# Will this change to a Trainium2 kernel pass its check?

The kernel runs 3 model parts in a row (swinl, vae, smol135) on the 8 cores of one Trainium2 chip. It is written with Tile and Bass and kept as a source tree under src/, which a build step joins into one file. The check builds it, runs it in the instruction-level simulator with the race detector on, and compares the outputs with a reference. The source before the change passes.

## The change

~~~diff
--- a/src/common/consts.py
+++ b/src/common/consts.py
@@ -1,48 +1,55 @@
 from src.common.dt import ALU, BF
-from src.common.stream import issue, landed
-VECTORS = [
-    ("swinl_g_a", 6), ("swinl_b_a", 6), ("swinl_b_q", 3), ("swinl_b_k", 3), ("swinl_g_m", 6), ("swinl_b_m", 6),
-    ("swinl_b_up", 24), ("vae_g_r1", 4), ("vae_b_r1", 4), ("vae_b_c1c", 4), ("vae_time", 4), ("vae_g_r2", 4),
-    ("vae_b_r2", 4), ("vae_b_c2c", 4), ("vae_g_at", 4), ("vae_b_at", 4), ("vae_b_q", 4), ("vae_b_k", 4), ("vae_b_v", 4),
-    ("smol135_g_a", 5), ("smol135_g_m", 5),
+from src.common.stream import landed, ring
+EARLY = [("swinl_g_a", 6), ("swinl_b_a", 6), ("swinl_b_q", 3), ("swinl_b_k", 3)]
+LATE = [
+    ("swinl_g_m", 6), ("swinl_b_m", 6), ("swinl_b_up", 24), ("vae_g_r1", 4), ("vae_b_r1", 4), ("vae_b_c1c", 4), ("vae_time", 4),
+    ("vae_g_r2", 4), ("vae_b_r2", 4), ("vae_b_c2c", 4), ("vae_g_at", 4), ("vae_b_at", 4), ("vae_b_q", 4), ("vae_b_v", 4),
+    ("smol135_g_a", 5), ("smol135_g_m", 5), ("smol135_cos", 1), ("smol135_sin", 1),
 ]
-LOADS = len(VECTORS) + 2
-ROWS = sum(n for _, n in VECTORS)
-LANDED = (14, 16 * LOADS)
-ROW_OF, at = {}, 0
-for name_, n_ in VECTORS:
-    ROW_OF[name_], at = at, at + n_
+L_EARLY = (14, 16 * len(EARLY))
+L_LATE = (14, L_EARLY[1] + 16 * (len(LATE) + 2))
+ROWS = [sum(n for _, n in part) for part in (EARLY, LATE)]
+COLUMN, at_ = {}, 0
+for name_, n_ in EARLY + LATE:
+    COLUMN[name_], at_ = at_, at_ + n_
 def vec(k, name, i=0, n=1):
-    return k.t["vecs"][:, ROW_OF[name] + i : ROW_OF[name] + i + n]
+    return k.t["vecs"][:, COLUMN[name] + i : COLUMN[name] + i + n]
+def loads(k, part):
+    tag, rows, out, row = (L_EARLY, L_LATE)[part], k.t[f"vecrows{part}"], [], 0
+    wait = [(ring(k, L_EARLY[0]), L_EARLY[1])] if part else []
+    for name, n in (EARLY, LATE)[part]:
+        src = k.ins[name]
+        flat = src[:, :].rearrange("o c -> (o c)") if len(src.shape) == 2 else src[:]
+        size = flat.shape[0]
+        if size == 32:
+            out.append((tag, rows[row : row + 1, :].rearrange("o (q c) -> o q c", q=4), flat.rearrange("(o q c) -> o q c", o=1, q=1).to_broadcast([1, 4, 32])))
+        else:
+            full = size // 128
+            out.append((tag, rows[row : row + full, :], flat[: 128 * full].rearrange("(r c) -> r c", c=128), *wait))
+            if full < n:
+                out.append((tag, rows[row + full : row + n, : size - 128 * full], flat[128 * full :].rearrange("(r c) -> r c", r=1)))
+        row, wait = row + n, []
+    return out
 def make(k):
     t, pool, done = k.t, k.pool, k.sem("consts")
-    loads = []
-    for name, n in VECTORS:
-        flat = k.ins[name][:, :].rearrange("o c -> (o c)") if name == "vae_time" else k.ins[name][:]
-        full, row = flat.shape[0] // 128, ROW_OF[name]
-        loads.append((LANDED, t["vecrows"][row : row + full, :], flat[: 128 * full].rearrange("(r c) -> r c", c=128)))
-        if full < n:
-            rest = flat.shape[0] - 128 * full
-            loads.append((LANDED, t["vecrows"][row + full : row + n, :rest], flat[128 * full :].rearrange("(r c) -> r c", r=1)))
-    assert len(loads) == LOADS
-    k.dve.memset(t["vecrows"], 0.0).then_inc(k.sem("consts.clear"), 1)
-    k.act.wait_ge(k.sem("consts.clear"), 1)
-    issue(k, loads, k.act)
     steps = k.sem("consts.steps")
-    pool.memset(t["mhalf"], -0.5).then_inc(done, 1)
     pool.memset(t["ident"], 0.0).then_inc(steps, 1)
     pool.memset(t["flip"], 0.0).then_inc(steps, 1)
     pool.memset(t["ones"], 1.0)
+    pool.memset(t["mhalf"], -0.5).then_inc(done, 1)
     pool.wait_ge(steps, 1)
     pool.affine_select(t["ident"], t["ident"], [[-1, 128]], ALU.not_equal, 1.0, base=0, channel_multiplier=1).then_inc(done, 1)
     pool.wait_ge(steps, 2)
     flip = t["flip"].rearrange("p (j u) -> p j u", j=4)
     pool.affine_select(flip, flip, [[-32, 4], [1, 32]], ALU.not_equal, 1.0, base=-31, channel_multiplier=1).then_inc(done, 1)
-def transpose_vectors(k, bank):
+def clear(k):
+    k.dve.memset(k.t["vecrows1"], 0.0).then_inc(k.sem("consts.clear"), 1)
+def turn(k, part, bank):
+    rows, first = ROWS[part], part * ROWS[0]
     k.pe.wait_ge(k.sem("consts"), 2)
-    k.pe.wait_ge(*landed(k, LANDED))
-    out = k.bank16[bank][:, :ROWS]
-    k.pe.transpose(out, k.t["vecrows"][:ROWS, :], k.t["ident"][:ROWS, :ROWS]).then_inc(k.sem("vecs"), 1)
-    k.dve.wait_ge(k.sem("vecs"), 1)
-    k.dve.tensor_copy(k.t["vecs"][:, :ROWS], out).then_inc(k.sem("vecs"), 1)
+    k.pe.wait_ge(*landed(k, (L_EARLY, L_LATE)[part]))
+    out = k.bank16[bank][:, :rows]
+    k.pe.transpose(out, k.t[f"vecrows{part}"][:rows, :], k.t["ident"][:rows, :rows]).then_inc(k.sem("vecs"), 1)
+    k.dve.wait_ge(k.sem("vecs"), 2 * part + 1)
+    k.dve.tensor_copy(k.t["vecs"][:, first : first + rows], out).then_inc(k.sem("vecs"), 1)
 
--- a/src/schedule.py
+++ b/src/schedule.py
@@ -10,27 +10,32 @@
 from src.vae import attend, conv, hand, query, vout
 from src.vae import loads as vae_loads
 def load(k):
+    stream.issue(k, [*consts.loads(k, 0), *swinl_loads.value_bias(k)], k.act)
     swinl_loads.inputs(k)
-    stream.issue(k, swinl_loads.rows(k), k.act)
-    stream.issue(k, vae_loads.rows(k), k.act)
-    stream.issue(k, smol_loads.angles(k), k.act)
     stream.issue(k, swinl_loads.attention(k))
     swinl_loads.own_rows(k)
-    stream.issue(k, swinl_loads.mlp(k))
+    consts.clear(k)
+    small = [*consts.loads(k, 1), *swinl_loads.rows(k), *vae_loads.rows(k)]
+    k.sp.wait_ge(k.sem("consts.clear"), 1)
+    for i, one in enumerate(swinl_loads.mlp(k)):
+        stream.issue(k, [one, *small[6 * i : 6 * i + 6]])
     stream.issue(k, vae_loads.all_of(k))
-    stream.issue(k, smol_loads.cache(k))
-    stream.issue(k, smol_loads.weights(k))
+    stream.issue(k, smol_loads.cache(k, "k"))
+    stream.issue(k, smol_loads.attention(k, (k.sem("gn2.in"), 16)))
+    stream.issue(k, smol_loads.cache(k, "v"))
+    stream.issue(k, smol_loads.mlp(k, (k.sem("x2r.in"), 16)))
 def swinl(k):
     consts.make(k)
     qkv.prepare(k)
     hand.prepare(k)
     prep.constants(k)
-    consts.transpose_vectors(k, 7)
+    consts.turn(k, 0, 7)
     ln1.run(k)
     qkv.first(k)
     attn.run(k)
     mixx.send(k, "attn.mixed")
     hand.pads(k)
+    consts.turn(k, 1, 3)
     wo.run(k)
     ln2.run(k)
     up.run(k)
@@ -43,8 +48,8 @@
     hand.exchange_edges(k)
     down.matmuls(k, 0, 1, 8, 24)
     down.evacuate(k, 0, 1)
+    hand.edges(k)
     out.send(k, stage0, 0)
-    hand.edges(k)
     down.matmuls(k, 1, 0, 0, 12)
     conv.first_norm(k)
     down.matmuls(k, 1, 0, 12, 18)
@@ -54,12 +59,12 @@
     down.evacuate(k, 1, 0)
     down.matmuls(k, 1, 1, 0, 24)
     down.evacuate(k, 1, 1)
-    out.send(k, stage0, 1)
     query.turn_weights(k)
     prep.rotation(k)
     for chunk in range(3):
         prep.turn_keys(k, chunk, chunk % 2, (k.sem("kT.dve"), 4))
     conv.second_norm(k)
+    out.send(k, stage0, 1)
     conv.second(k)
     conv.residual(k)
     for chunk in range(3, 9):
--- a/src/smol135/config.py
+++ b/src/smol135/config.py
@@ -9,7 +9,6 @@
 FAR = 2.0 ** 100
 BLOCKS = 66
 L_K, L_V, L_QK, L_WV, L_O, L_GU, L_DN = (6, 64), (7, 48), (8, 80), (9, 48), (10, 48), (11, 80), (12, 32)
-L_ROWS = (15, 192)
 B_X, B_MS, B_QK, B_ROT, B_S = 4, 5, 6, (0, 1), 7
 B_MX, B_MB, B_MIX, B_SUM, B_NEW = 4, 5, 2, 3, 6
 B_MT, B_O, B_MS2, B_GU, B_DN, B_OUT = 0, 1, 4, 5, (6, 7), (2, 3)
--- a/src/smol135/loads.py
+++ b/src/smol135/loads.py
@@ -5,30 +5,24 @@
         (tag, out[:, :4], in_[:512].rearrange("(k p) m -> p k m", p=128), *waits),
         (tag, out[:64, 4], in_[512:]),
     ]
-def cache(k):
-    loads = []
-    for tag, name, old in ((c.L_K, "k", 48), (c.L_V, "v", 32)):
-        past = k.ins[f"smol135_{name}_past"][:, :, :, :].rearrange("b j (p n) e -> p (b j) (n e)", p=128)
-        waits = (ring(k, tag[0]), old), (k.sem("up.pe"), 24)
-        loads.append((tag, k.t[f"smol.{name}c"].rearrange("p q n e -> p q (n e)"), past, *waits))
-    return loads
-def weights(k):
-    t, ins = k.t, k.ins
-    w = lambda name: ins[f"smol135_{name}"][:, :]
-    old = lambda slot: (ring(k, slot), 16)
+def cache(k, name):
+    tag, old = (c.L_K, 48) if name == "k" else (c.L_V, 32)
+    past = k.ins[f"smol135_{name}_past"][:, :, :, :].rearrange("b j (p n) e -> p (b j) (n e)", p=128)
+    out = k.t[f"smol.{name}c"].rearrange("p q n e -> p q (n e)")
+    return [(tag, out, past, (ring(k, tag[0]), old), (k.sem("up.pe"), 24))]
+def attention(k, *waits):
+    t, w, old = k.t, lambda name: k.ins[f"smol135_{name}"][:, :], lambda slot: (ring(k, slot), 16)
     return [
-        *split(c.L_QK, t["smol.w_qk"][:, :, : c.DIM], w("w_q"), old(8), (k.sem("down.pe"), 4)),
+        *split(c.L_QK, t["smol.w_qk"][:, :, : c.DIM], w("w_q"), old(8), (k.sem("down.pe"), 4), *waits),
         *split(c.L_QK, t["smol.w_qk"][:, :, c.DIM :], w("w_k")),
         *split(c.L_WV, t["smol.w_v"], w("w_v"), old(9)),
         *split(c.L_O, t["smol.w_o"], w("w_o"), old(10)),
-        *split(c.L_GU, t["smol.w_gu"][:, :, : 2 * c.HID], w("w_gate"), old(11)),
+    ]
+def mlp(k, *waits):
+    t, w, old = k.t, lambda name: k.ins[f"smol135_{name}"][:, :], lambda slot: (ring(k, slot), 16)
+    return [
+        *split(c.L_GU, t["smol.w_gu"][:, :, : 2 * c.HID], w("w_gate"), old(11), *waits),
         *split(c.L_GU, t["smol.w_gu"][:, :, 2 * c.HID :], w("w_up")),
         (c.L_DN, t["smol.w_dn"][: c.HID], w("w_down").rearrange("(k p) m -> p k m", p=c.HID), old(12)),
     ]
-def angles(k):
-    t, ins = k.t, k.ins
-    return [
-        (c.L_ROWS, t["smol.angle"][32 * q : 32 * q + 32, i : i + 1], ins[f"smol135_{n}"][:, :].rearrange("o c -> c o"))
-        for q in range(4) for i, n in enumerate(("cos", "sin"))
-    ]
 
--- a/src/smol135/plan.py
+++ b/src/smol135/plan.py
@@ -54,7 +54,7 @@
         ("smol.y2", [576], BF, "sffn", "end"),
     ),
     *stack(
-        203680,
+        203936,
         ("smol.onesf", [128], F32, "start", "end"),
         ("smol.maskL", [128], BF, "start", "scores"),
         ("smol.maskR", [18], BF, "start", "scores"),
@@ -62,7 +62,6 @@
         ("smol.sel", [16], F32, "start", "end"),
         ("smol.i2", [64], BF, "start", "sqkv"),
         ("smol.rot", [64], BF, "start", "sqkv"),
-        ("smol.angle", [2], BF, "start", "sqkv"),
         ("smol.sign", [1], F32, "start", "sqkv"),
         ("smol.cosin", [2], F32, "start", "sqkv"),
         ("smol.xo", [5, 2], BF, "start", "sqkv"),
--- a/src/smol135/prep.py
+++ b/src/smol135/prep.py
@@ -1,3 +1,4 @@
+from src.common.consts import vec
 from src.common.dt import ALU
 from src.common.stream import landed
 from src.smol135 import config as c
@@ -37,10 +38,9 @@
     ident, i2, rot, cosin = t["ident"], t["smol.i2"], t["smol.rot"], t["smol.cosin"]
     k.dve.wait_ge(k.sem("consts"), 3)
     k.dve.wait_ge(k.sem("smol.consts"), 7)
-    k.dve.wait_ge(*landed(k, c.L_ROWS))
     k.dve.tensor_tensor(i2, ident[:, :64], ident[:, 64:], ALU.add).then_inc(s, 1)
-    k.dve.tensor_copy(cosin[:, 0:1], t["smol.angle"][:, 0:1]).then_inc(s, 1)
-    k.dve.tensor_tensor(cosin[:, 1:2], t["smol.angle"][:, 1:2], t["smol.sign"], ALU.mult).then_inc(s, 1)
+    k.dve.tensor_copy(cosin[:, 0:1], vec(k, "smol135_cos")).then_inc(s, 1)
+    k.dve.tensor_tensor(cosin[:, 1:2], vec(k, "smol135_sin"), t["smol.sign"], ALU.mult).then_inc(s, 1)
     k.dve.wait_ge(s, 3)
     k.dve.tensor_scalar(rot, i2, cosin[:, 0:1], None, ALU.mult).then_inc(s, 1)
     k.dve.wait_ge(s, 4)
--- a/src/swinl/attn.py
+++ b/src/swinl/attn.py
@@ -14,7 +14,6 @@
     pe_program(k)
     dve_program(k)
     act_program(k)
-    pool_program(k)
 def scores(k, i):
     g, b = divmod(i, c.BLOCKS)
     t, out = k.t, k.bank[c.B_S[i % RING_S]][:, : c.WIN]
@@ -95,6 +94,12 @@
             q = s // 2 - 1
             k.dve.wait_ge(k.sem("attn.exp"), 2 * q + 2)
             k.dve.reciprocal(rin[:, 2 * q : 2 * q + 2], total[:, 2 * q : 2 * q + 2]).then_inc(k.sem("attn.rin"), 1)
+        if s % 2 and 3 <= s <= c.TILES + 1:
+            q = (s - 3) // 2
+            k.dve.wait_ge(k.sem("attn.rin"), q + 1)
+            for i in (2 * q, 2 * q + 1):
+                tile = k.t["swinl.p"][:, i % RING_P]
+                k.dve.tensor_scalar(tile, tile, rin[:, i : i + 1], None, ALU.mult).then_inc(k.sem("attn.scaled"), 1)
         q = (s - LAG - 2) // 2
         if s % 2 == 0 and 0 <= q < PAIRS and q % 5 not in ON_ACT:
             copy(k, q, k.dve)
@@ -132,9 +137,4 @@
 def mix_copy(k, g):
     k.act.wait_ge(k.sem("attn.mix"), g + 1)
     k.act.copy(k.t["swinl.mixT"][:, g], k.bank[c.B_MIX[g % 2]][:, : c.WIN]).then_inc(k.sem("attn.mixed"), 1)
-def pool_program(k):
-    p, rin = k.t["swinl.p"], k.t["swinl.rin"]
-    for i in range(c.TILES):
-        k.pool.wait_ge(k.sem("attn.rin"), i // 2 + 1)
-        k.pool.tensor_scalar(p[:, i % RING_P], p[:, i % RING_P], rin[:, i : i + 1], None, ALU.mult).then_inc(k.sem("attn.scaled"), 1)
 
--- a/src/swinl/config.py
+++ b/src/swinl/config.py
@@ -12,7 +12,7 @@
 L_X = ((0, 16), (1, 16), (2, 16))
 L_Q, L_K, L_V, L_BIAS, L_XR, L_O = (3, 16), (4, 16), (5, 16), (6, 48), (7, 32), (8, 16)
 L_UP, L_DOWN = ((9, 16), (10, 16), (11, 16)), ((12, 16), (13, 16))
-L_ROWS = (15, 192)
+L_BV, L_ROWS = (15, 16), (15, 64)
 B_Q, B_K, B_V = 6, 7, (0, 1, 2)
 B_S, B_PT, B_MIX = (0, 1, 2), (3, 4, 5), (6, 7)
 B_WO = ((0, 1), (2, 3))
--- a/src/swinl/loads.py
+++ b/src/swinl/loads.py
@@ -1,5 +1,6 @@
 from concourse import bass
 from src.common import exchange, stream
+from src.common.stream import landed
 from src.swinl import config as c
 def ktiles(ap):
     return ap.rearrange("(k p) m -> p k m", p=128)
@@ -34,12 +35,12 @@
         *[(c.L_UP[i], t["swinl.w_up"][:, :, 1024 * i : 1024 * (i + 1)], up[:, :, 1024 * i : 1024 * (i + 1)]) for i in range(3)],
         *[(c.L_DOWN[i], t["swinl.w_down"][:, 12 * i : 12 * (i + 1)], down[:, 12 * i : 12 * (i + 1)]) for i in range(2)],
     ]
+def value_bias(k):
+    return [(c.L_BV, k.t["swinl.bv"], k.ins["swinl_b_v"][:].partition_broadcast(128))]
 def rows(k):
-    t, ins = k.t, k.ins
-    row = lambda name: ins[name][:].rearrange("(o c) -> o c", o=1)
+    t, row = k.t, lambda name: k.ins[name][:].rearrange("(o c) -> o c", o=1)
     return [
-        (c.L_ROWS, t["swinl.bv"], ins["swinl_b_v"][:].partition_broadcast(128)),
-        (c.L_ROWS, t["swinl.rows"][0:1, 0], row("swinl_b_o")),
+        (c.L_ROWS, t["swinl.rows"][0:1, 0], row("swinl_b_o"), landed(k, c.L_BV)),
         (c.L_ROWS, t["swinl.rows"][0:1, 1], row("swinl_b_down")),
     ]
 
--- a/src/swinl/plan.py
+++ b/src/swinl/plan.py
@@ -53,7 +53,8 @@
         ("ident", [128], BF, "start", "end"),
         ("flip", [128], BF, "start", "attn"),
         ("ones", [128], BF, "start", "end"),
-        ("vecrows", [128], BF, "start", "start"),
+        ("vecrows0", [128], BF, "start", "start"),
+        ("vecrows1", [128], BF, "start", "wo"),
         ("vecs", [128], F32, "start", "end"),
         ("mhalf", [8], F32, "start", "end"),
         ("vae.row_o", [512], BF, "start", "vout"),
--- a/src/swinl/qkv.py
+++ b/src/swinl/qkv.py
@@ -42,7 +42,7 @@
     out, src = k.t["swinl.kT"][:, g], k.bank[c.B_K][:, : c.WIN]
     k.act.activation(out, src, ACT.Identity, bias=vec(k, "swinl_b_k", g)).then_inc(k.sem("qkv.act"), 1)
 def v_evacuate(k):
-    k.dve.wait_ge(*landed(k, c.L_ROWS))
+    k.dve.wait_ge(*landed(k, c.L_BV))
     for i in range(3):
         k.dve.wait_ge(k.sem("qkv.pe"), 3 + i)
         k.dve.tensor_tensor(k.t["swinl.v"][:, i], k.bank[c.B_V[i]][:, : c.HALF], k.t["swinl.bv"], ALU.add).then_inc(k.sem("qkv.dve"), 1)
--- a/src/vae/config.py
+++ b/src/vae/config.py
@@ -7,7 +7,7 @@
 Q = OWN + SHARED
 EPS, SCALE = 1e-6, 0.044194174
 L_C1, L_K, L_Q, L_C2, L_V, L_O = (0, 32), (1, 32), (2, 32), (3, 32), (4, 32), (5, 32)
-L_ROWS = (15, 192)
+L_ROWS = (15, 64)
 B_HAND, B_GROUP = 0, 1
 B_C1, B_C2 = (2, 3, 4, 5), (0, 1, 6, 7)
 B_KT = (0, 1)
~~~

## Review

The diff adds consts.turn(k, 1, 3) between attn.run and wo.run in src/schedule.py, and its hunk of src/swinl/config.py lists bank 3 in B_PT and in B_WO. What do attn.py's programs issue on PE, and who last reads bank 3 before that turn?

~~~text
$ cat -n src/swinl/attn.py | sed -n '1,80p'
1	from src.common.dt import ACT, ALU, AX
2	from src.common.stream import landed
3	from src.swinl import config as c
4	from src.swinl import qkv
5	LAG = 4
6	RING_S, RING_P, RING_T = 3, 6, 3
7	PAIRS = c.TILES // 2
8	ON_ACT = (1, 3)
9	LATER = {2: ("q", 1), 4: ("k", 1), 6: ("q", 2), 8: ("k", 2)}
10	def copies(q, on_act):
11	    mine = [p for p in range(5) if (p in ON_ACT) == on_act]
12	    return len(mine) * (q // 5) + sum(p <= q % 5 for p in mine)
13	def run(k):
14	    pe_program(k)
15	    dve_program(k)
16	    act_program(k)
17	    pool_program(k)
18	def scores(k, i):
19	    g, b = divmod(i, c.BLOCKS)
20	    t, out = k.t, k.bank[c.B_S[i % RING_S]][:, : c.WIN]
21	    if i >= RING_S:
22	        k.pe.wait_ge(k.sem("attn.exp"), i - RING_S + 1)
23	    if b == 0:
24	        k.pe.wait_ge(k.sem("qkv.dve"), (4, 5, 6)[g])
25	        k.pe.wait_ge(k.sem("qkv.act"), (2, 4, 6)[g])
26	    first = 288 - 32 * b
27	    k.pe.matmul(out, t["flip"], t["swinl.bias"][:, g, first : first + c.WIN], start=True, stop=False)
28	    k.pe.matmul(out, t["swinl.qbd"][:, g, b], t["swinl.kT"][:, g], start=False, stop=True).then_inc(k.sem("attn.scores"), 1)
29	def turn(k, q):
30	    bank, p = k.bank16[c.B_PT[q % RING_T]], k.t["swinl.p"]
31	    if q >= RING_T:
32	        k.pe.wait_ge(k.sem("attn.copy_act" if (q - RING_T) % 5 in ON_ACT else "attn.copy_dve"), copies(q - RING_T, (q - RING_T) % 5 in ON_ACT))
33	    for odd in (0, 1):
34	        i = 2 * q + odd
35	        k.pe.wait_ge(k.sem("attn.scaled"), i + 1)
36	        tile = p[:, i % RING_P]
37	        for chunk in (0, 1):
38	            k.pe.transpose(bank[:, 256 * chunk + 128 * odd : 256 * chunk + 128 * (odd + 1)], tile[:, 128 * chunk : 128 * (chunk + 1)], k.t["ident"])
39	        last = k.pe.transpose(bank[64 * odd : 64 * odd + 64, 512:640], tile[:, 256:320], k.t["ident"])
40	    last.then_inc(k.sem("attn.turned"), 1)
41	def mix(k, g):
42	    v, pT, bank = k.t["swinl.v"], k.t["swinl.pT"][:, g % 2], k.bank[c.B_MIX[g % 2]]
43	    k.pe.wait_ge(k.sem("attn.copy_act"), copies(5 * g + 4, True))
44	    k.pe.wait_ge(k.sem("attn.copy_dve"), copies(5 * g + 4, False))
45	    if g == 0:
46	        k.pe.wait_ge(k.sem("qkv.act"), 6)
47	        k.pe.wait_ge(k.sem("qkv.dve"), 6)
48	    if g == 2:
49	        k.pe.wait_ge(k.sem("attn.mixed"), 1)
50	    for step in range(4):
51	        if step == 3:
52	            k.pe.wait_ge(k.sem("attn.half"), g + 1)
53	        for j in range(4):
54	            head = slice(128 * g + 32 * j, 128 * g + 32 * j + 32)
55	            out = bank[32 * j : 32 * j + 32, : c.WIN]
56	            if step in (0, 2):
57	                chunk = step // 2
58	                rhs = pT[:, :, 256 * chunk : 256 * (chunk + 1)].rearrange("p q (o h u) -> p q o h u", o=2, h=4)[:, :, :, j]
59	                lhsT = v[:, chunk, head]
60	                out = out.rearrange("p (q o u) -> p q o u", q=5, o=2)
61	            else:
62	                odd = step // 2
63	                rows = slice(64 * odd, 64 * odd + 64)
64	                rhs = pT[rows, :, 512 + 32 * j : 544 + 32 * j]
65	                lhsT = v[rows, 2, head]
66	                out = out.rearrange("p (q o u) -> p q o u", q=5, o=2)[:, :, odd]
67	            last = k.pe.matmul(out, lhsT, rhs, start=step == 0, stop=step == 3)
68	        if step == 1:
69	            last.then_inc(k.sem("attn.half"), 1)
70	    last.then_inc(k.sem("attn.mix"), 1)
71	def pe_program(k):
72	    k.pe.wait_ge(k.sem("consts"), 3)
73	    k.pe.wait_ge(*landed(k, c.L_BIAS))
74	    for s in range(c.TILES + LAG + 2):
75	        if s in LATER:
76	            kind, g = LATER[s]
77	            (qkv.q_matmuls if kind == "q" else qkv.k_matmuls)(k, g)
78	        if s < c.TILES:
79	            scores(k, s)
80	        if s >= LAG and (s - LAG) % 2 and (s - LAG) // 2 < PAIRS:
~~~

mix for group 2 waits at lines 43-44 for every copy out of the B_PT banks, so PE order puts the added turn after those reads. Rest of attn.py, from the diff's hunk at dve_program: in what order does DVE now run reciprocal, scaling and copies, and can a wait in that order block against PE or ACT? Also, does anything guard rewriting swinl.p while PE transposes it?

~~~text
$ cat -n src/swinl/attn.py | sed -n '80,141p'
80	        if s >= LAG and (s - LAG) % 2 and (s - LAG) // 2 < PAIRS:
81	            q = (s - LAG) // 2
82	            turn(k, q)
83	            if q % 5 == 0 and q:
84	                mix(k, q // 5 - 1)
85	    mix(k, 2)
86	def dve_program(k):
87	    nmx, total, rin = k.t["swinl.nmx"], k.t["swinl.sum"], k.t["swinl.rin"]
88	    for s in range(c.TILES + LAG + 4):
89	        if s < c.TILES:
90	            k.dve.wait_ge(k.sem("attn.scores"), s + 1)
91	            k.dve.tensor_reduce(nmx[:, s : s + 1], k.bank[c.B_S[s % RING_S]][:, : c.WIN], AX.X, ALU.max, negate=True).then_inc(k.sem("attn.max"), 1)
92	        if s in LATER and LATER[s][0] == "q":
93	            qkv.q_evacuate(k, LATER[s][1], k.dve, 4 + 2 * LATER[s][1])
94	        if s % 2 == 0 and 2 <= s <= c.TILES:
95	            q = s // 2 - 1
96	            k.dve.wait_ge(k.sem("attn.exp"), 2 * q + 2)
97	            k.dve.reciprocal(rin[:, 2 * q : 2 * q + 2], total[:, 2 * q : 2 * q + 2]).then_inc(k.sem("attn.rin"), 1)
98	        q = (s - LAG - 2) // 2
99	        if s % 2 == 0 and 0 <= q < PAIRS and q % 5 not in ON_ACT:
100	            copy(k, q, k.dve)
101	def copy(k, q, engine):
102	    engine.wait_ge(k.sem("attn.turned"), q + 1)
103	    if q >= 10:
104	        engine.wait_ge(k.sem("attn.mix"), 1)
105	    out, in_ = k.t["swinl.pT"][:, q // 5 % 2, q % 5], k.bank16[c.B_PT[q % RING_T]][:, :640]
106	    if engine is k.act:
107	        k.act.copy(out, in_).then_inc(k.sem("attn.copy_act"), 1)
108	    else:
109	        k.dve.tensor_copy(out, in_).then_inc(k.sem("attn.copy_dve"), 1)
110	def act_program(k):
111	    p, nmx, total = k.t["swinl.p"], k.t["swinl.nmx"], k.t["swinl.sum"]
112	    for s in range(c.TILES + LAG + 4):
113	        if s < c.TILES:
114	            k.act.wait_ge(k.sem("attn.max"), s + 1)
115	            if s >= RING_P:
116	                k.act.wait_ge(k.sem("attn.turned"), (s - RING_P) // 2 + 1)
117	            k.act.activation(
118	                p[:, s % RING_P], k.bank[c.B_S[s % RING_S]][:, : c.WIN], ACT.Exp, bias=nmx[:, s : s + 1], accum_out=total[:, s : s + 1],
119	            ).then_inc(k.sem("attn.exp"), 1)
120	        if s in LATER:
121	            kind, g = LATER[s]
122	            if kind == "q":
123	                qkv.q_evacuate(k, g, k.act, 4 + 2 * g)
124	            else:
125	                qkv.k_evacuate(k, g, 5 + 2 * g)
126	        q = (s - LAG - 2) // 2
127	        if s % 2 == 0 and 0 <= q < PAIRS and q % 5 in ON_ACT:
128	            copy(k, q, k.act)
129	        if s % 2 == 0 and q in (6, 11):
130	            mix_copy(k, q // 5 - 1)
131	    mix_copy(k, 2)
132	def mix_copy(k, g):
133	    k.act.wait_ge(k.sem("attn.mix"), g + 1)
134	    k.act.copy(k.t["swinl.mixT"][:, g], k.bank[c.B_MIX[g % 2]][:, : c.WIN]).then_inc(k.sem("attn.mixed"), 1)
135	def pool_program(k):
136	    p, rin = k.t["swinl.p"], k.t["swinl.rin"]
137	    for i in range(c.TILES):
138	        k.pool.wait_ge(k.sem("attn.rin"), i // 2 + 1)
139	        k.pool.tensor_scalar(p[:, i % RING_P], p[:, i % RING_P], rin[:, i : i + 1], None, ALU.mult).then_inc(k.sem("attn.scaled"), 1)
~~~

DVE scales pair q at step 2q+3, and PE turns it at step 2q+5; ACT rewrites swinl.p after attn.turned (lines 115-116), so no cycle shows there. Bank 3 is open: turn's tensor_copy reads it on DVE while B_WO also names bank 3. From the diff's wo.run following consts.turn: what does PE wait for in wo before writing bank 3?

~~~text
$ cat -n src/swinl/wo.py | sed -n '1,60p'
1	from src.common import pe
2	from src.common.stream import landed
3	from src.swinl import config as c
4	from src.swinl.mixx import COUNT
5	def run(k):
6	    t, ident = k.t, k.t["ident"]
7	    mixall, w, xr, brow = t["swinl.mixall"], t["swinl.w_o"], t["swinl.xr"], t["swinl.rows"]
8	    def out(part, half):
9	        lo, hi = c.CUTS[half]
10	        return k.bank[c.B_WO[part][half]][: c.PART[part], : hi - lo]
11	    def heads(part, half, g):
12	        lo, hi = c.CUTS[half]
13	        cols = slice(c.COLS[part], c.COLS[part + 1])
14	        return [(mixall[:, 3 * hh + g, cols], w[:, 3 * hh + g, lo:hi]) for hh in (0, 1)]
15	    k.pe.wait_ge(*landed(k, c.L_XR))
16	    k.pe.wait_ge(*landed(k, c.L_ROWS))
17	    k.pe.wait_ge(*landed(k, c.L_O))
18	    k.pe.wait_ge(k.sem("attn.exp"), c.TILES)
19	    k.pe.wait_ge(k.sem("attn.copy_dve"), 9)
20	    for part in (0, 1):
21	        n = c.PART[part]
22	        for half, (lo, hi) in enumerate(c.CUTS):
23	            pe.group(k, out(part, half), [(ident[:n, :n], xr[:n, part, lo:hi]), (t["ones"][0:1, :n], brow[0:1, 0, lo:hi])], stop=False)
24	    for g in range(c.GROUPS):
25	        k.pe.wait_ge(k.sem(f"mixx.in{g}"), COUNT)
26	        for part in (0, 1):
27	            for half in (0, 1):
28	                last = pe.group(k, out(part, half), heads(part, half, g), start=False, stop=g == 2)
29	                if g == 2:
30	                    last.then_inc(k.sem("wo.pe"), 1)
~~~

DVE now scales swinl.p, and Pool no longer runs through the waits on attn.rin. Other Pool work may therefore start earlier, an open hazard beside bank 3 and the moved loads. From the diff's pool_program hunk: which lines of src/ issue work or waits on Pool?

~~~text
$ grep -rnE 'k\.pool|[^_]pool\.|pool[,)]' src
src/swinl/mixx.py:20:    for arm, rank in exchange.arms(k.pool):
src/swinl/mixx.py:28:            k.pool.wait_ge(k.sem(after), g + 1)
src/swinl/ln2.py:19:        k.pool.wait_ge(stats, 3 * part + 3)
src/swinl/attn.py:138:        k.pool.wait_ge(k.sem("attn.rin"), i // 2 + 1)
src/swinl/attn.py:139:        k.pool.tensor_scalar(p[:, i % RING_P], p[:, i % RING_P], rin[:, i : i + 1], None, ALU.mult).then_inc(k.sem("attn.scaled"), 1)
src/swinl/qkv.py:50:    k.pool.memset(k.t["swinl.qbd"], 0.0).then_inc(k.sem("qkv.clear"), 1)
src/swinl/out.py:4:    for arm, rank in exchange.arms(k.pool):
src/swinl/out.py:8:        k.pool.wait_ge(k.sem("down.y0"), 2 * part + 2)
src/swinl/ln1.py:24:        k.pool.wait_ge(stats, 3 * (i + 1))
src/vae/vout.py:53:    for arm, rank in exchange.arms(k.pool):
src/vae/vout.py:57:        k.pool.wait_ge(k.sem("vout.y1_act"), 1)
src/vae/vout.py:58:        k.pool.wait_ge(k.sem("vout.y1_dve"), 1)
src/vae/query.py:38:    k.pool.wait_ge(k.sem("x2r.act"), 2)
src/vae/hand.py:5:    t, pool, steps = k.t, k.pool, k.sem("vae.consts")
src/vae/hand.py:7:    pool.memset(t["vae.identf"], 0.0).then_inc(from_, 1)
src/vae/hand.py:8:    pool.wait_ge(from_, 1)
src/vae/hand.py:9:    pool.affine_select(t["vae.identf"], t["vae.identf"], [[-1, 128]], ALU.not_equal, 1.0, base=0, channel_multiplier=1).then_inc(steps, 1)
src/vae/hand.py:11:    pool.memset(t["vae.group"], 1.0 / 16).then_inc(from_, 1)
src/vae/hand.py:12:    pool.wait_ge(from_, 2)
src/vae/hand.py:13:    pool.affine_select(g, g, [[-16, 8], [0, 16]], ALU.is_ge, 0.0, base=0, channel_multiplier=1).then_inc(from_, 1)
src/vae/hand.py:14:    pool.wait_ge(from_, 3)
src/vae/hand.py:15:    pool.affine_select(g, g, [[16, 8], [0, 16]], ALU.is_ge, 0.0, base=15, channel_multiplier=-1).then_inc(steps, 1)
src/vae/hand.py:17:    t, pool, steps = k.t, k.pool, k.sem("vae.consts")
src/vae/hand.py:18:    pool.wait_ge(k.sem("attn.mixed"), 3)
src/vae/hand.py:19:    pool.memset(t["vae.s1"], 0.0).then_inc(steps, 1)
src/vae/hand.py:20:    pool.memset(t["vae.s2"], 0.0).then_inc(steps, 1)
src/vae/hand.py:39:    k.pool.wait_ge(s, 7)
src/vae/hand.py:43:    k.pool.wait_ge(k.sem("hand.in"), 16)
src/vae/hand.py:44:    for _, rank in exchange.arms(k.pool):
src/vae/hand.py:46:        k.pool.tensor_copy(xT[:, :, : c.HALO], every[:, left[0], left[1]]).then_inc(k.sem("hand.edges"), 1)
src/vae/hand.py:47:        k.pool.tensor_copy(xT[:, :, c.HALO + c.OWN :], every[:, right[0], right[1]]).then_inc(k.sem("hand.edges"), 1)
src/vae/conv.py:46:    k.pool.wait_ge(k.sem("gn2.stats"), 4)
src/vae/conv.py:78:    k.pool.wait_ge(s, 8)
src/vae/conv.py:79:    k.pool.wait_ge(k.sem("x2.act"), 5)
src/schedule.py:89:    for _, rank in exchange.arms(k.pool):
src/schedule.py:90:        k.pool.wait_ge(k.sem("sent"), mixx.sent(rank) + 6 * 16 + 4 * 8)
src/common/ctx.py:6:        self.pe, self.act, self.dve, self.pool, self.sp = nc.tensor, nc.scalar, nc.vector, nc.gpsimd, nc.sync
src/common/consts.py:18:    t, pool, done = k.t, k.pool, k.sem("consts")
src/common/consts.py:32:    pool.memset(t["mhalf"], -0.5).then_inc(done, 1)
src/common/consts.py:33:    pool.memset(t["ident"], 0.0).then_inc(steps, 1)
(86 lines in all)
~~~

wo.py lines 15-23 show no wait on vecs before PE writes B_WO[1][1]; hand.pads waits for attn.mixed at hand.py line 18, so Pool cannot clear vae tiles early there. From sem("vecs") in the diff's turn: which lines of src/ wait on or increment vecs, or call consts.vec?

~~~text
$ grep -rnE '"vecs"|consts.ready|vec\(k|import.*\bvec\b|CUTS =|PART =|B_WO =' src
src/swinl/config.py:7:PART = (96, 64)
src/swinl/config.py:18:B_WO = ((0, 1), (2, 3))
src/swinl/config.py:22:CUTS = ((0, 512), (512, 768))
src/swinl/ln2.py:2:from src.common.consts import vec
src/swinl/ln2.py:35:            gain, bias = vec(k, "swinl_g_m", kt), vec(k, "swinl_b_m", kt)
src/swinl/plan.py:57:        ("vecs", [128], F32, "start", "end"),
src/swinl/up.py:2:from src.common.consts import vec
src/swinl/up.py:23:        k.act.activation(hidT[:, m], src, ACT.Gelu_apprx_tanh, bias=vec(k, "swinl_b_up", m)).then_inc(k.sem("up.act"), 1)
src/swinl/qkv.py:2:from src.common.consts import vec
src/swinl/qkv.py:38:            last = k.dve.tensor_scalar(out, in_, vec(k, "swinl_b_q", g)[rows], c.SCALE, ALU.add, ALU.mult)
src/swinl/qkv.py:43:    k.act.activation(out, src, ACT.Identity, bias=vec(k, "swinl_b_k", g)).then_inc(k.sem("qkv.act"), 1)
src/swinl/qkv.py:60:    k.dve.tensor_scalar(k.t["swinl.bqs"], vec(k, "swinl_b_q", 0, 3), c.SCALE, None, ALU.mult).then_inc(k.sem("qkv.bqs"), 1)
src/swinl/ln1.py:2:from src.common.consts import vec
src/swinl/ln1.py:33:    k.dve.wait_ge(k.sem("vecs"), 2)
src/swinl/ln1.py:35:        src, gain, bias = k.bank16[kt][:, : c.WIN], vec(k, "swinl_g_a", kt), vec(k, "swinl_b_a", kt)
src/swinl/ln1.py:37:            k.act.wait_ge(k.sem("vecs"), 2)
src/vae/vout.py:2:from src.common.consts import vec
src/vae/vout.py:31:            k.act.activation(mv[:, co], src, ACT.Identity, bias=vec(k, "vae_b_v", co)).then_inc(k.sem("tiles.act"), 1)
src/vae/vout.py:34:            k.dve.tensor_scalar(mv[:, co], src, vec(k, "vae_b_v", co), None, ALU.add).then_inc(k.sem("tiles.dve"), 1)
src/vae/query.py:2:from src.common.consts import vec
src/vae/query.py:43:    groupnorm.affine(k, 2, "gn3", stats, vec(k, "vae_g_at", 0, 4), vec(k, "vae_b_at", 0, 4), k.bank[c.B_GROUP3], c.EPS)
src/vae/query.py:65:            k.act.activation(qT[:, co], src, ACT.Identity, bias=vec(k, "vae_b_q", co)).then_inc(on_act, 1)
src/vae/query.py:68:            k.dve.tensor_scalar(qT[:, co], src, vec(k, "vae_b_q", co), None, ALU.add).then_inc(on_dve, 1)
src/vae/conv.py:2:from src.common.consts import vec
src/vae/conv.py:29:    k.dve.tensor_tensor(t["vae.shift"], vec(k, "vae_b_c1c", 0, 4), vec(k, "vae_time", 0, 4), ALU.add)
src/vae/conv.py:32:    groupnorm.affine(k, 0, "gn1", stats, vec(k, "vae_g_r1", 0, 4), vec(k, "vae_b_r1", 0, 4), k.bank[c.B_GROUP], c.EPS)
src/vae/conv.py:53:    groupnorm.affine(k, 1, "gn2", stats, vec(k, "vae_g_r2", 0, 4), vec(k, "vae_b_r2", 0, 4), k.bank[c.B_GROUP], c.EPS, shift=t["vae.shift"])
src/vae/conv.py:70:            x2[:, co], k.bank[c.B_C2[co]][:, : c.OWN], vec(k, "vae_b_c2c", co), t["vae.xT"][:, co, c.HALO : c.HALO + c.OWN], ALU.add, ALU.add,
src/common/consts.py:15:def vec(k, name, i=0, n=1):
src/common/consts.py:16:    return k.t["vecs"][:, ROW_OF[name] + i : ROW_OF[name] + i + n]
src/common/consts.py:45:    k.pe.transpose(out, k.t["vecrows"][:ROWS, :], k.t["ident"][:ROWS, :ROWS]).then_inc(k.sem("vecs"), 1)
src/common/consts.py:46:    k.dve.wait_ge(k.sem("vecs"), 1)
src/common/consts.py:47:    k.dve.tensor_copy(k.t["vecs"][:, :ROWS], out).then_inc(k.sem("vecs"), 1)
src/smol135/ffn.py:2:from src.common.consts import vec
src/smol135/ffn.py:38:    gain = vec(k, "smol135_g_m", 0, 5).unsqueeze(2)
src/smol135/qkv.py:2:from src.common.consts import vec
src/smol135/qkv.py:28:    gain = vec(k, "smol135_g_a", 0, 5).unsqueeze(2).to_broadcast([128, 5, c.OWN])
~~~

wo.py lines 9-10 take the address in bank 3 from c.CUTS and c.PART, which the diff's hunk of src/swinl/config.py does not show. From that hunk: do CUTS, PART and B_WO make the write of part 1, half 1 overlap the first columns of bank 3, whose first 92 BF columns turn fills?

~~~text
$ cat -n src/swinl/config.py | sed -n '1,40p'
1	WIN, DIM, HID = 320, 768, 3072
2	KT = DIM // 128
3	HALF = DIM // 2
4	GROUPS, BLOCKS = 3, 10
5	TILES = GROUPS * BLOCKS
6	SCALE, EPS = 0.176776695, 1e-5
7	PART = (96, 64)
8	COLS = (0, 96, 160)
9	HT = HID // 128
10	ROWS = (128, 128, 64)
11	SPAN = 608
12	L_X = ((0, 16), (1, 16), (2, 16))
13	L_Q, L_K, L_V, L_BIAS, L_XR, L_O = (3, 16), (4, 16), (5, 16), (6, 48), (7, 32), (8, 16)
14	L_UP, L_DOWN = ((9, 16), (10, 16), (11, 16)), ((12, 16), (13, 16))
15	L_ROWS = (15, 192)
16	B_Q, B_K, B_V = 6, 7, (0, 1, 2)
17	B_S, B_PT, B_MIX = (0, 1, 2), (3, 4, 5), (6, 7)
18	B_WO = ((0, 1), (2, 3))
19	B_LN2 = ((4, 5), (6, 7))
20	B_UP = (0, 1, 2, 3)
21	B_DOWN = ((4, 5), (6, 7))
22	CUTS = ((0, 512), (512, 768))
~~~

The order of PE after turn also rests on what pe.group adds to a matmul and on how k.bank and k.bank16 are made, both named in wo.py and consts.py. From pe.group and k.bank16: where are they defined in src/?

~~~text
$ grep -rnE 'def group|bank16|self\.bank|psum|def landed|def ring|def issue' src
src/swinl/ln2.py:28:            bank = k.bank16[c.B_LN2[part][kt % 2]][:, 128 * (kt // 2) : 128 * (kt // 2) + n]
src/swinl/ln2.py:34:            src = k.bank16[c.B_LN2[part][kt % 2]][:, 128 * (kt // 2) : 128 * (kt // 2) + n]
src/swinl/attn.py:30:    bank, p = k.bank16[c.B_PT[q % RING_T]], k.t["swinl.p"]
src/swinl/attn.py:105:    out, in_ = k.t["swinl.pT"][:, q // 5 % 2, q % 5], k.bank16[c.B_PT[q % RING_T]][:, :640]
src/swinl/ln1.py:29:            out = k.bank16[kt][:, 128 * i : 128 * i + n]
src/swinl/ln1.py:35:        src, gain, bias = k.bank16[kt][:, : c.WIN], vec(k, "swinl_g_a", kt), vec(k, "swinl_b_a", kt)
src/vae/vout.py:15:        bank = k.bank16[c.B_MT[kt % 2]][:, 128 * (kt // 2) : 128 * (kt // 2) + c.Q]
src/vae/vout.py:18:        src = k.bank16[c.B_MT[kt % 2]][:, 128 * (kt // 2) : 128 * (kt // 2) + c.Q]
src/vae/query.py:11:        bank = k.bank16[c.B_KT[co % 2]]
src/vae/hand.py:23:    bank, y0 = k.bank16[c.B_HAND], k.t["swinl.y0"]
src/vae/hand.py:33:    k.dve.tensor_copy(own, k.bank16[c.B_HAND][:, : c.KT * c.OWN].rearrange("p (k n) -> p k n", k=c.KT)).then_inc(s, 1)
src/vae/attend.py:41:        out = k.bank16[c.B_PT[r // 4]][: c.OWN, c.Q * (r % 4) : c.Q * (r % 4 + 1)]
src/vae/attend.py:47:    k.act.copy(flat[: c.OWN, : 4 * c.Q], k.bank16[c.B_PT[0]][: c.OWN, : 4 * c.Q]).then_inc(k.sem("vattn.pT"), 1)
src/vae/attend.py:49:    k.dve.tensor_copy(flat[: c.OWN, 4 * c.Q :], k.bank16[c.B_PT[1]][: c.OWN, : 4 * c.Q]).then_inc(k.sem("vattn.pT_dve"), 1)
src/common/ctx.py:8:        self.bank, self.bank16 = banks.place(nc)
src/common/banks.py:4:    wide = [nc.alloc_psum_tensor(f"bank{b}", [128, 512], F32) for b in range(BANKS)]
src/common/stream.py:2:def ring(k, slot):
src/common/stream.py:5:def landed(k, tag):
src/common/stream.py:8:def issue(k, loads, queue=None):
src/common/consts.py:44:    out = k.bank16[bank][:, :ROWS]
src/common/pe.py:1:def group(k, out, pairs, start=True, stop=True):
src/smol135/mix.py:20:    k.dve.tensor_reduce(t["smol.psum"], t["smol.p"].rearrange("p (n r) -> p r n", r=c.ROWS), AX.X, ALU.add).then_inc(s, 1)
src/smol135/mix.py:22:    k.pe.matmul(k.bank[c.B_SUM][: c.ROWS, 0:1], t["smol.psum"], t["smol.onesf"][:, 0:1], start=True, stop=True).then_inc(k.sem("smix.sum"), 1)
src/smol135/plan.py:38:        ("smol.psum", [18], F32, "smix", "smix"),
src/smol135/ffn.py:10:    bank = k.bank16[c.B_MT][:, : 5 * c.TOK].rearrange("p (k n) -> p k n", k=5)
src/smol135/qkv.py:11:    bank = k.bank16[c.B_X][:, : 4 * c.TOK].rearrange("p (k n) -> p k n", k=4)
src/smol135/prep.py:59:        last = k.pe.transpose(k.bank16[bank][:, 128 * (i - lo) : 128 * (i - lo + 1)], kc[:, i], k.t["ident"])
src/smol135/prep.py:62:    k.act.copy(kc[:, lo:hi].rearrange("p i s -> p (i s)"), k.bank16[bank][:, : 128 * (hi - lo)]).then_inc(k.sem("keys.act"), 1)
~~~

config.py lines 7, 18 and 22 put wo's part 1, half 1 at bank 3, rows 0-63, columns 0-255; no printed vecs wait stands on PE. pe.group and the bank views are still unread. From banks.py line 4 and stream.py in the last grep: do bank and bank16 alias, and do landed or issue bring waits of their own?

~~~text
$ grep -rnE 'alloc|return|matmul|wait_ge|dma_start|then_inc|assert|limit|bitcast|view|for ' src/common
src/common/ctx.py:12:            self.named[name] = self.tc.alloc_semaphore(name.replace(".", "_"), fresh=True)
src/common/ctx.py:13:        return self.named[name]
src/common/arena.py:9:    return [*swinl.TENSORS, *vae.TENSORS, *smol135.TENSORS]
src/common/arena.py:12:    for name, at, free, dt, first, last in plan:
src/common/arena.py:14:        assert at % 32 == 0 and at + size <= SIZE, (name, at, size)
src/common/arena.py:16:        assert a <= b, name
src/common/arena.py:17:        for other, at2, end2, a2, b2 in spans:
src/common/arena.py:19:            assert apart, f"{name} and {other} share bytes while both are in use"
src/common/arena.py:25:    nc.alloc_sbuf_tensor("arena", [128, SIZE // 4], list(BYTES)[1])
src/common/arena.py:27:    for name, at, free, dt, _, _ in plan:
src/common/arena.py:28:        handle = nc.alloc_sbuf_tensor_at(name.replace(".", "_"), [128, *free], dt, offset=base + at)
src/common/arena.py:30:    return out
src/common/banks.py:4:    wide = [nc.alloc_psum_tensor(f"bank{b}", [128, 512], F32) for b in range(BANKS)]
src/common/banks.py:5:    return [w[:] for w in wide], [w.bitcast(BF)[:] for w in wide]
src/common/stream.py:3:    assert 0 <= slot < RING
src/common/stream.py:4:    return k.sem(f"ring{slot}")
src/common/stream.py:7:    return ring(k, slot), value
src/common/stream.py:10:    for (slot, _), out, in_, *waits in loads:
src/common/stream.py:11:        for wait in waits:
src/common/stream.py:12:            queue.wait_ge(*wait)
src/common/stream.py:13:        queue.dma_start(out, in_).then_inc(ring(k, slot), 16)
src/common/consts.py:10:ROWS = sum(n for _, n in VECTORS)
src/common/consts.py:13:for name_, n_ in VECTORS:
src/common/consts.py:16:    return k.t["vecs"][:, ROW_OF[name] + i : ROW_OF[name] + i + n]
src/common/consts.py:20:    for name, n in VECTORS:
src/common/consts.py:27:    assert len(loads) == LOADS
src/common/consts.py:28:    k.dve.memset(t["vecrows"], 0.0).then_inc(k.sem("consts.clear"), 1)
src/common/consts.py:29:    k.act.wait_ge(k.sem("consts.clear"), 1)
src/common/consts.py:32:    pool.memset(t["mhalf"], -0.5).then_inc(done, 1)
src/common/consts.py:33:    pool.memset(t["ident"], 0.0).then_inc(steps, 1)
src/common/consts.py:34:    pool.memset(t["flip"], 0.0).then_inc(steps, 1)
src/common/consts.py:36:    pool.wait_ge(steps, 1)
src/common/consts.py:37:    pool.affine_select(t["ident"], t["ident"], [[-1, 128]], ALU.not_equal, 1.0, base=0, channel_multiplier=1).then_inc(done, 1)
src/common/consts.py:38:    pool.wait_ge(steps, 2)
src/common/consts.py:40:    pool.affine_select(flip, flip, [[-32, 4], [1, 32]], ALU.not_equal, 1.0, base=-31, channel_multiplier=1).then_inc(done, 1)
src/common/consts.py:42:    k.pe.wait_ge(k.sem("consts"), 2)
src/common/consts.py:43:    k.pe.wait_ge(*landed(k, LANDED))
src/common/consts.py:45:    k.pe.transpose(out, k.t["vecrows"][:ROWS, :], k.t["ident"][:ROWS, :ROWS]).then_inc(k.sem("vecs"), 1)
src/common/consts.py:46:    k.dve.wait_ge(k.sem("vecs"), 1)
src/common/consts.py:47:    k.dve.tensor_copy(k.t["vecs"][:, :ROWS], out).then_inc(k.sem("vecs"), 1)
(90 lines in all)
~~~

The vecs grep shows waits for 2 at ln1.py lines 33 and 37, and the diff adds vecrows1 with lifetime start to wo. From plan.py line 57 and the diff's stack hunk: at what offset does the stack with vecrows1 begin, and what later entries does it hold?

~~~text
$ cat -n src/swinl/plan.py | sed -n '1,80p'
1	from src.common.dt import BF, F32
2	from src.common.layout import stack
3	TENSORS = [
4	    *stack(
5	        0,
6	        ("swinl.w_up", [6, 3072], BF, "start", "up"),
7	        ("swinl.w_down", [24, 768], BF, "start", "gn2"),
8	        ("swinl.w_q", [6, 384], BF, "start", "attn"),
9	        ("swinl.w_k", [6, 384], BF, "start", "attn"),
10	        ("swinl.w_v", [6, 384], BF, "start", "qkv"),
11	        ("swinl.w_o", [6, 768], BF, "start", "wo"),
12	    ),
13	    *stack(
14	        121344,
15	        ("swinl.xw", [3, 768], BF, "start", "ln1"),
16	        ("swinl.xn", [3, 768], BF, "ln1", "qkv"),
17	        ("swinl.hT", [6, 320], BF, "ln1", "attn"),
18	        ("swinl.qbd", [3, 10, 128], BF, "start", "attn"),
19	        ("swinl.kT", [3, 320], BF, "qkv", "attn"),
20	        ("swinl.v", [3, 384], BF, "qkv", "attn"),
21	        ("swinl.bias", [3, 608], BF, "start", "attn"),
22	        ("swinl.p", [6, 320], BF, "attn", "attn"),
23	        ("swinl.pT", [2, 5, 640], BF, "attn", "attn"),
24	    ),
25	    *stack(
26	        121344,
27	        ("swinl.x1", [2, 768], F32, "wo", "gn2"),
28	        ("swinl.xn2", [2, 768], BF, "ln2", "up"),
29	        ("swinl.h2T", [6, 160], BF, "ln2", "up"),
30	        ("swinl.hidT", [24, 160], BF, "up", "gn2"),
31	        ("swinl.y0", [2, 768], BF, "down", "end"),
32	    ),
33	    *stack(
34	        166592,
35	        ("swinl.mixT", [3, 320], BF, "attn", "wo"),
36	        ("swinl.mixall", [6, 160], BF, "start", "wo"),
37	        ("swinl.xr", [2, 768], BF, "start", "wo"),
38	    ),
39	    *stack(
40	        195392,
41	        ("swinl.bv", [384], BF, "start", "qkv"),
42	        ("swinl.rows", [2, 768], BF, "start", "down"),
43	        ("swinl.st", [3, 2, 6], F32, "ln1", "ln1"),
44	        ("swinl.mv", [3, 2], F32, "ln1", "ln1"),
45	        ("swinl.rs", [3, 2], F32, "ln1", "ln1"),
46	        ("swinl.nmx", [30], F32, "attn", "attn"),
47	        ("swinl.sum", [30], F32, "attn", "attn"),
48	        ("swinl.rin", [30], F32, "attn", "attn"),
49	        ("swinl.st2", [2, 2, 6], F32, "ln2", "ln2"),
50	        ("swinl.mv2", [2, 2], F32, "ln2", "ln2"),
51	        ("swinl.rs2", [2, 2], F32, "ln2", "ln2"),
52	        ("swinl.bqs", [3], F32, "start", "attn"),
53	        ("ident", [128], BF, "start", "end"),
54	        ("flip", [128], BF, "start", "attn"),
55	        ("ones", [128], BF, "start", "end"),
56	        ("vecrows", [128], BF, "start", "start"),
57	        ("vecs", [128], F32, "start", "end"),
58	        ("mhalf", [8], F32, "start", "end"),
59	        ("vae.row_o", [512], BF, "start", "vout"),
60	        ("vae.group", [128], F32, "start", "gather"),
61	        ("vae.identf", [128], F32, "start", "vout"),
62	    ),
63	]
~~~

The waits of wo.py lines 15-19 include landed L_XR, L_ROWS and L_O, whose loads could depend on DVE. From the diff's hunks of src/swinl/loads.py: which waits do own_rows, attention and mlp carry, and does any of them follow the DVE copy into vecs?

~~~text
$ cat -n src/swinl/loads.py | sed -n '1,46p'
1	from concourse import bass
2	from src.common import exchange, stream
3	from src.swinl import config as c
4	def ktiles(ap):
5	    return ap.rearrange("(k p) m -> p k m", p=128)
6	def inputs(k):
7	    x, xw = k.ins["swinl_x"], k.t["swinl.xw"]
8	    for _, r in exchange.arms(k.sp):
9	        w0 = c.WIN * (r // 2)
10	        stream.issue(k, [(c.L_X[i], xw[: c.ROWS[i], i], x[w0 + 128 * i : w0 + 128 * i + c.ROWS[i], :]) for i in range(3)])
11	def own_rows(k):
12	    x, xr = k.ins["swinl_x"], k.t["swinl.xr"]
13	    for _, r in exchange.arms(k.sp):
14	        a, b = c.PART
15	        stream.issue(k, [
16	            (c.L_XR, xr[:a, 0], x[a * r : a * r + a, :]),
17	            (c.L_XR, xr[:b, 1], x[768 + b * r : 768 + b * r + b, :]),
18	        ])
19	def attention(k):
20	    t, ins = k.t, k.ins
21	    bias = ins["swinl_pos_bias"]
22	    table = lambda g: bass.AP(bias, 4 * g * 2559 + 960, [[2559, 4], [1, 32], [1, c.SPAN]])
23	    return [
24	        (c.L_Q, t["swinl.w_q"], ktiles(ins["swinl_w_q"][:, :])),
25	        (c.L_K, t["swinl.w_k"], ktiles(ins["swinl_w_k"][:, :])),
26	        (c.L_V, t["swinl.w_v"], ktiles(ins["swinl_w_v"][:, :])),
27	        *[(c.L_BIAS, t["swinl.bias"][:, g], table(g)) for g in range(c.GROUPS)],
28	    ]
29	def mlp(k):
30	    t, ins = k.t, k.ins
31	    up, down = ktiles(ins["swinl_w_up"][:, :]), ktiles(ins["swinl_w_down"][:, :])
32	    return [
33	        (c.L_O, t["swinl.w_o"], ktiles(ins["swinl_w_o"][:, :])),
34	        *[(c.L_UP[i], t["swinl.w_up"][:, :, 1024 * i : 1024 * (i + 1)], up[:, :, 1024 * i : 1024 * (i + 1)]) for i in range(3)],
35	        *[(c.L_DOWN[i], t["swinl.w_down"][:, 12 * i : 12 * (i + 1)], down[:, 12 * i : 12 * (i + 1)]) for i in range(2)],
36	    ]
37	def rows(k):
38	    t, ins = k.t, k.ins
39	    row = lambda name: ins[name][:].rearrange("(o c) -> o c", o=1)
40	    return [
41	        (c.L_ROWS, t["swinl.bv"], ins["swinl_b_v"][:].partition_broadcast(128)),
42	        (c.L_ROWS, t["swinl.rows"][0:1, 0], row("swinl_b_o")),
43	        (c.L_ROWS, t["swinl.rows"][0:1, 1], row("swinl_b_down")),
44	    ]
~~~

banks.py lines 4-5 make bank16 a bitcast of bank; stream.py lines 10-13 issue only the listed waits and then the load; loads.py lines 16-17, 23-27 and 33-35 carry no waits. Arena.py lines 14 and 19 check size and overlap. From the diff's hunk of src/smol135/plan.py: what does the stack based at 203680 hold with smol.angle?

~~~text
$ cat -n src/smol135/plan.py | sed -n '54,110p'
54	        ("smol.y2", [576], BF, "sffn", "end"),
55	    ),
56	    *stack(
57	        203680,
58	        ("smol.onesf", [128], F32, "start", "end"),
59	        ("smol.maskL", [128], BF, "start", "scores"),
60	        ("smol.maskR", [18], BF, "start", "scores"),
61	        ("smol.diag", [6], F32, "start", "smix"),
62	        ("smol.sel", [16], F32, "start", "end"),
63	        ("smol.i2", [64], BF, "start", "sqkv"),
64	        ("smol.rot", [64], BF, "start", "sqkv"),
65	        ("smol.angle", [2], BF, "start", "sqkv"),
66	        ("smol.sign", [1], F32, "start", "sqkv"),
67	        ("smol.cosin", [2], F32, "start", "sqkv"),
68	        ("smol.xo", [5, 2], BF, "start", "sqkv"),
69	        ("smol.q2", [2, 2, 12], BF, "start", "scores"),
70	    ),
71	]
~~~

The diff moves hand.edges and out.send on Pool and puts waits on gn2.in and x2r.in on SP; hand.py line 43, out.py line 8 and conv.py lines 46 and 78 were printed as Pool waits. From those names: who increments or waits on them?

~~~text
$ grep -rnE 'SIZE =|"hand\.(edges|in)"|"down\.y0"|"gn2\.(stats|in)"|"x2r\.(in|act)"|"x2\.act"|"down\.pe"|arms\(k\.pool|wait_.*vecs|def (send|edges|group|stack)|pe\.matmul\(|tensor\.matmul' src
src/swinl/down.py:24:        mm.then_inc(k.sem("down.pe"), 1)
src/swinl/down.py:27:    k.dve.wait_ge(k.sem("down.pe"), 2 * part + half + 1)
src/swinl/down.py:29:    k.dve.tensor_tensor(y0[:n, part, lo:hi], bank(k, part, half), x1[:n, part, lo:hi], ALU.add).then_inc(k.sem("down.y0"), 1)
src/swinl/mixx.py:18:def send(k, after):
src/swinl/mixx.py:20:    for arm, rank in exchange.arms(k.pool):
src/swinl/attn.py:27:    k.pe.matmul(out, t["flip"], t["swinl.bias"][:, g, first : first + c.WIN], start=True, stop=False)
src/swinl/attn.py:28:    k.pe.matmul(out, t["swinl.qbd"][:, g, b], t["swinl.kT"][:, g], start=False, stop=True).then_inc(k.sem("attn.scores"), 1)
src/swinl/attn.py:67:            last = k.pe.matmul(out, lhsT, rhs, start=step == 0, stop=step == 3)
src/swinl/out.py:3:def send(k, stage, part):
src/swinl/out.py:4:    for arm, rank in exchange.arms(k.pool):
src/swinl/out.py:8:        k.pool.wait_ge(k.sem("down.y0"), 2 * part + 2)
src/swinl/ln1.py:33:    k.dve.wait_ge(k.sem("vecs"), 2)
src/swinl/ln1.py:37:            k.act.wait_ge(k.sem("vecs"), 2)
src/vae/vout.py:36:    k.pe.wait_ge(k.sem("x2r.act"), 2)
src/vae/vout.py:39:        k.pe.matmul(k.bank[c.B_RES[half]][: c.Q, :256], t["ones"][0:1, : c.Q], t["vae.row_o"][0:1, cols], start=False, stop=False, skip_group_check=True)
src/vae/vout.py:45:            last = k.pe.matmul(out, mv[:, co], t["vae.w_o"][:, co, cols], start=False, stop=co == c.KT - 1, skip_group_check=True)
src/vae/vout.py:52:def send(k, stage):
src/vae/vout.py:53:    for arm, rank in exchange.arms(k.pool):
src/vae/query.py:33:            last = k.pe.matmul(bank[:, cols], x2q[:, kt], identf, start=kt % 2 == 0, stop=False, skip_group_check=True)
src/vae/query.py:37:        k.act.copy(t["vae.x2r"][:, 256 * half : 256 * half + 256][: c.OWN], k.bank[c.B_RES[half]][: c.OWN, :256]).then_inc(k.sem("x2r.act"), 1)
src/vae/query.py:38:    k.pool.wait_ge(k.sem("x2r.act"), 2)
src/vae/query.py:39:    exchange.gather(k, t["vae.x2rows"][: c.OWN], t["vae.x2r"][: c.OWN], k.sem("x2r.in"), k.sem("sent"))
src/vae/query.py:85:            last = k.pe.matmul(k.bank[banks[o]][:, : c.Q], w[:, i, 128 * o : 128 * (o + 1)], x[:, i], start=i == 0, stop=i == c.KT - 1)
src/vae/hand.py:22:    k.pe.wait_ge(k.sem("down.y0"), 1)
src/vae/hand.py:40:    exchange.gather(k, t["vae.all1"], mine, k.sem("hand.in"), k.sem("sent"))
src/vae/hand.py:41:def edges(k):
src/vae/hand.py:43:    k.pool.wait_ge(k.sem("hand.in"), 16)
src/vae/hand.py:44:    for _, rank in exchange.arms(k.pool):
src/vae/hand.py:46:        k.pool.tensor_copy(xT[:, :, : c.HALO], every[:, left[0], left[1]]).then_inc(k.sem("hand.edges"), 1)
src/vae/hand.py:47:        k.pool.tensor_copy(xT[:, :, c.HALO + c.OWN :], every[:, right[0], right[1]]).then_inc(k.sem("hand.edges"), 1)
src/vae/conv.py:11:                last = k.pe.matmul(
src/vae/conv.py:31:    k.dve.wait_ge(k.sem("hand.in"), 16)
src/vae/conv.py:36:    k.act.wait_ge(k.sem("hand.edges"), 2)
src/vae/conv.py:40:    k.pe.wait_ge(k.sem("down.y0"), 2)
src/vae/conv.py:45:        k.dve.bn_stats(k.t["vae.mine2"][:, 6 * co : 6 * co + 6], k.bank[c.B_C1[co]][:, 1 : 1 + c.OWN]).then_inc(k.sem("gn2.stats"), 1)
src/vae/conv.py:46:    k.pool.wait_ge(k.sem("gn2.stats"), 4)
src/vae/conv.py:47:    exchange.gather(k, k.t["vae.all2"], k.t["vae.mine2"], k.sem("gn2.in"), k.sem("sent"))
src/vae/conv.py:52:    k.dve.wait_ge(k.sem("gn2.in"), 16)
src/vae/conv.py:60:    k.pe.wait_ge(k.sem("down.y0"), 4)
src/vae/conv.py:75:        k.act.copy(t["vae.x2b"][:, co], x2[:, co]).then_inc(k.sem("x2.act"), 1)
(73 lines in all)
~~~

The last result placed hand.in, gn2.in and x2r.in partly, but did not show SIZE, the body of pe.group or how the Pool order closes; these stay open, as does any later wait of 4 on vecs. Bank 3 is decided: wo.py lines 15-23 hold no wait for the DVE copy. Does the check report a conflict of PE and DVE on bank 3?

## Verdict

1. The change splits the vector transpose. consts.turn(k, 1, 3) now runs between attn.run and wo.run: PE transposes vecrows1 into bank 3, DVE waits for vecs at 3 and copies bank 3 into vecs.
2. Before, the single transpose used bank 7 ahead of ln1, and ln1.py lines 33 and 37 waited for vecs at 2.
3. Earlier use of bank 3 is closed: attn.py lines 43-44 and 85 make PE wait for all B_PT copies before the last mix.
4. Later use likely fires. wo.py lines 20-23 let PE write B_WO[1][1], bank 3 (config.py line 18), rows 0-63, columns 0-255 (lines 7 and 22). banks.py lines 4-5 make bank16 a bitcast of the same bank, and the turn uses its first 92 BF columns. The waits at wo.py lines 15-19 are for loads, attn.exp and attn.copy_dve at 9; the loads printed in loads.py lines 11-44 carry no wait on the copy, and the DVE work for attn.copy_dve precedes it. Nothing printed makes PE wait for vecs at 4, so the PE write and the DVE read are unordered.
5. Softmax scaling on DVE is closed: attn.rin, attn.scaled and attn.turned (attn.py lines 35, 96-97, 115-116) order it without a cycle. hand.py line 18 holds back Pool's clears in hand.pads.
6. Open: arena SIZE, the moved Pool sends, the gn2.in and x2r.in waits on SP, and the later readers of vecs. They weigh less than step 4. A data race is likely.

Forecast: data race.

## The check

~~~text
tile_stack_swinl_vae_smol135.py: 42 modules, 1848 lines
E   concourse.bass_interp.WorkerRaceCondition: Worker process crashed during simulation: 1 (exit code 1), 2 (exit code 1), 3 (exit code 1), 4 (exit code 1), 5 (exit code 1), 6 (exit code 1), 7 (exit code 1), 8 (exit code 1)
E   Worker 1 raised bass_rust.PsumBankConflict: PSUM bank conflict (core 0): PE WRITE(bank3) and the earlier DVE READ(bank3) both use PSUM bank 3, partitions 0-31, and nothing orders them: the earlier instruction is DVE instruction #112 and engine PE is only synchronized with DVE instructions through #111. Two engines may not access one 2048-byte PSUM bank within the same 32-partition quadrant at the same time, reads included and whether or not their bytes overlap (here partitions 0-127 on DVE and 0-63 on PE): the bank is one single-ported RAM per partition and the hardware does not arbitrate. On trn2 the NEFF runs to completion and NRT reports TRAINIUM_NC_ERROR_TYPE_PSUM_COLLISION (NRT_EXEC_COMPLETED_WITH_ERR, code 1004), a colliding read can return corrupted data and a colliding Activation or DVE write is mostly dropped; measured for every pairing of a PE write, an Activation read or write and a DVE read or write in one block, clean across quadrants and across banks. Order the two with a semaphore wait, or put them on different banks. (neuron-cc's scheduler fences such pairs, in a 
E   Prior Instruction I-8314 : DVE TensorCopy wait:S[vecs]>=3 out=[dt.float32@timed_kernel/vecs_134_set+18:[[128, 128], [1, 92]]] in=[dt.bfloat16@bank3_set:[[1024, 128], [1, 92]]]  update:S[vecs]++1 layer=timed_kernel
E   Current Instruction I-8326 :  PE Matmult out=[dt.float32@bank3_set:[[512, 64], [1, 256]]] in=[dt.bfloat16@timed_kernel/swinl_xr_116_set+1280:[[1536, 64], [1, 256]], dt.bfloat16@timed_kernel/ident_129_set:[[128, 64], [1, 64]]] start_tensor_calc=True stop_tensor_calc=False tile_size=(64, 64) tile_position=(0, 0)  layer=timed_kernel
E   Prior READ AP: PhysicalAccessPattern(ap=[[1024, 128], [1, 92]], offset=0, dtype=dt.bfloat16, dynamic_ap_info=None, memref='bank3', memsetref='bank3_set', shape_register=None, bass_ap=None)
E   Current WRITE AP: PhysicalAccessPattern(ap=[[512, 64], [1, 256]], offset=0, dtype=dt.float32, dynamic_ap_info=None, memref='bank3', memsetref='bank3_set', shape_register=None, bass_ap=None)
E   Prior Instruction Traceback:
E     File "test_sim_stack_swinl_vae_smol135.py", line 1161, in test_tile_stack_swinl_vae_smol135
E       _rtest()
E     File "test_sim_stack_swinl_vae_smol135.py", line 867, in test_tile_stack_swinl_vae_smol135
E       _ret = tile_stack_swinl_vae_smol135_kernel(tc, ins, outs)
E     File "src/main.py:16, in tile_stack_swinl_vae_smol135_kernel
E       schedule__run(tc, ins, outs)
E     File "src/schedule.py:105, in schedule__run
E       schedule__swinl(k)
E     File "src/schedule.py:38, in schedule__swinl
E       common_consts__turn(k, 1, 3)
E     File "src/common/consts.py:54, in common_consts__turn
E       k.dve.tensor_copy(k.t["vecs"][:, first : first + rows], out).then_inc(k.sem("vecs"), 1)
E   Current Instruction Traceback:
E     File "test_sim_stack_swinl_vae_smol135.py", line 1161, in test_tile_stack_swinl_vae_smol135
E       _rtest()
E     File "test_sim_stack_swinl_vae_smol135.py", line 867, in test_tile_stack_swinl_vae_smol135
E       _ret = tile_stack_swinl_vae_smol135_kernel(tc, ins, outs)
E     File "src/main.py:16, in tile_stack_swinl_vae_smol135_kernel
E       schedule__run(tc, ins, outs)
E     File "src/schedule.py:105, in schedule__run
E       schedule__swinl(k)
E     File "src/schedule.py:39, in schedule__swinl
E       swinl_wo__run(k)
E     File "src/swinl/wo.py:23, in swinl_wo__run
E       common_pe__group(k, out(part, half), [(ident[:n, :n], xr[:n, part, lo:hi]), (t["ones"][0:1, :n], brow[0:1, 0, lo:hi])], stop=False)
E     File "src/common/pe.py:4, in common_pe__group
E       last = k.pe.matmul(out, lhsT, rhs, start=start and i == 0, stop=stop and i == len(pairs) - 1)
E   (The other workers' errors are in this exception's `raised`, and on stderr.)
1 failed
~~~

## Finding the cause

The run confirmed the conflict: PE's write of bank 3 at src/swinl/wo.py line 23 meets the DVE copy of src/common/consts.py line 54, with no order between them. From the message's S[vecs] update: which lines of the changed src/ increment or wait for vecs, what count does the second turn reach, and where does turn stand against wo.run?

~~~text
$ grep -rnE 'sem\("vecs"\)|consts\.turn|wo\.run|ln2\.run|"attn.copy_dve"' src
src/swinl/attn.py:31:        k.pe.wait_ge(k.sem("attn.copy_act" if (q - RING_T) % 5 in ON_ACT else "attn.copy_dve"), copies(q - RING_T, (q - RING_T) % 5 in ON_ACT))
src/swinl/attn.py:43:    k.pe.wait_ge(k.sem("attn.copy_dve"), copies(5 * g + 4, False))
src/swinl/attn.py:114:        k.dve.tensor_copy(out, in_).then_inc(k.sem("attn.copy_dve"), 1)
src/swinl/wo.py:19:    k.pe.wait_ge(k.sem("attn.copy_dve"), 9)
src/swinl/ln1.py:33:    k.dve.wait_ge(k.sem("vecs"), 2)
src/swinl/ln1.py:37:            k.act.wait_ge(k.sem("vecs"), 2)
src/schedule.py:32:    consts.turn(k, 0, 7)
src/schedule.py:38:    consts.turn(k, 1, 3)
src/schedule.py:39:    wo.run(k)
src/schedule.py:40:    ln2.run(k)
src/common/consts.py:52:    k.pe.transpose(out, k.t[f"vecrows{part}"][:rows, :], k.t["ident"][:rows, :rows]).then_inc(k.sem("vecs"), 1)
src/common/consts.py:53:    k.dve.wait_ge(k.sem("vecs"), 2 * part + 1)
src/common/consts.py:54:    k.dve.tensor_copy(k.t["vecs"][:, first : first + rows], out).then_inc(k.sem("vecs"), 1)
~~~

The list shows four increments of vecs over the two turns, two from consts.py line 52 on PE and two from line 54 on DVE, with no PE wait for vecs. The copy at line 54 depends on vecs at 3, which PE reaches before wo.run. Does a PE wait for 4 ahead of wo's first group remove the conflict, and does the whole check pass?

The message names a PE Matmult write of bank3, rows 0-63, against the earlier DVE TensorCopy that reads bank3 into vecs, with PE synchronized with DVE only through the instruction before it. src/schedule.py line 38, added by the change, runs consts.turn(k, 1, 3): PE transposes into bank 3 (consts.py line 52, vecs 3), DVE waits for 3 and copies (lines 53-54, vecs 4). wo.run follows at line 39 and src/swinl/wo.py line 23 starts groups in banks 0 to 3 after waits that cover earlier DVE work, attn.copy_dve at 9 among them, but not vecs at 4. PE can therefore overwrite bank 3 while DVE reads it. The old turn used bank 7 before ln1, so wo needed no such wait.

~~~diff
--- a/src/swinl/wo.py
+++ b/src/swinl/wo.py
@@ -17,6 +17,7 @@
     k.pe.wait_ge(*landed(k, c.L_O))
     k.pe.wait_ge(k.sem("attn.exp"), c.TILES)
     k.pe.wait_ge(k.sem("attn.copy_dve"), 9)
+    k.pe.wait_ge(k.sem("vecs"), 4)
     for part in (0, 1):
         n = c.PART[part]
         for half, (lo, hi) in enumerate(c.CUTS):
~~~

The conflict on bank 3 should vanish, because PE waits for the DVE copy that takes vecs to 4, and that copy needs nothing from wo. The early and late vector loads and the new queue order stay as they are. A pass is likely; the moved Pool sends remain unproved.

~~~text
tile_stack_swinl_vae_smol135.py: 42 modules, 1849 lines
Relative error of output 0 in the simulator: 4.070e-03
Relative error of output 1 in the simulator: 4.721e-03
Relative error of output 2 in the simulator: 5.783e-03
1 passed
~~~

## Why

The change adds consts.turn(k, 1, 3) ahead of wo.run in src/schedule.py. There PE transposes vecrows1 into bank 3, and the DVE tensor_copy at src/common/consts.py line 54 reads bank 3 into vecs, taking semaphore vecs to 4. At src/swinl/wo.py line 23 PE then writes bank 3 again, after waits that include attn.copy_dve at 9 but not vecs at 4. The failed run reported this pair as a PsumBankConflict, with PE synchronized with DVE through instruction #111 while the copy was #112. Adding just the PE wait for vecs at 4 made the check pass, which isolates the cause.

In these runs, wo's reuse of bank 3 held when PE's waits covered the last DVE read of it (attn.copy_dve at 9 originally, vecs at 4 in the passing version), and failed when a later DVE read was left uncovered.

Read before the verdict: src/swinl/attn.py:1-80, src/swinl/attn.py:80-141, src/swinl/wo.py:1-60, src/swinl/config.py:1-40, src/swinl/plan.py:1-80, src/swinl/loads.py:1-46, src/smol135/plan.py:54-110.
